# Will this change to a Trainium2 kernel pass its check?

The kernel runs 3 model parts in a row (stable3, qwenmoe, mobilellm) on the 8 cores of one Trainium2 chip. It is written with Tile and Bass and kept as a source tree under src/, which a build step joins into one file. The check builds it, runs it in the instruction-level simulator with the race detector on, and compares the outputs with a reference. The source before the change passes.

## The change

~~~diff
--- a/src/common/arena.py
+++ b/src/common/arena.py
@@ -15,7 +15,7 @@
     "r4": ([128, 48], F32), "gate4": ([128, 144], F32), "up4": ([128, 144], F32), "silu4": ([128, 144], F32), "hid4": ([128, 3, 48], BF16),
     "part4": ([48, 1152], BF16), "got4": ([48, 8, 144], BF16), "y2": ([48, 144], BF16), "out2": ([48, 1152], BF16),
     "got1": ([96, 2048], BF16), "ht2": ([128, 8, 192], BF16), "gotf": ([48, 8, 144], BF16), "gq": ([48, 1922], BF16),
-    "out0": ([96, 2048], BF16), "out0r": ([96, 512], BF16), "out1": ([96, 2048], BF16),
+    "out0": ([96, 2560], BF16), "out1": ([96, 1152], BF16), "out1b": ([96, 896], BF16),
 }
 ZONES = {
     "low": {
--- a/src/common/exchange.py
+++ b/src/common/exchange.py
@@ -3,8 +3,8 @@
 from concourse.replica_groups import get_cc_xor_peer_info
 from src.common.kit import CORES, F32
 LANDINGS = {
-    "y0 parts": ("got1",), "h2": ("ht2",), "y1 parts": ("gotf",), "qkv parts": ("gq",), "y1 row parts": ("got2",), "mix": ("mt_all",),
-    "rows": ("out0", "out1"), "h4": ("h4a", "h4b", "ss_all"), "rest parts": ("got_o",), "mlp parts": ("got4",), "rest rows": ("out0r",),
+    "y0 parts": ("got1",), "h2": ("ht2",), "y1 parts": ("gotf",), "qkv parts": ("gq",), "row parts": ("got2", "got_o"), "mix": ("mt_all",),
+    "h4": ("h4a", "h4b", "ss_all"), "rest parts": ("got2",), "rows": ("out0", "out1"), "mlp parts": ("got4",), "rest rows": ("out1b",),
     "y2 rows": ("out2",),
 }
 class Exchange:
@@ -25,11 +25,12 @@
         return self.cc.remote_dma_broadcast_einops(dst, src, remote_sem=self.came, **pattern)
     def expect(self, count, hold=False):
         self.cc.wait_inc(self.came, count, acquire=[t[:] for t in self.tensors], block_collective=hold)
-    def rows_to_owners(self, dst, src):
+    def rows_to_owners(self, *blocks):
         n = 0
-        for half in range(2):
-            rows = slice(48 * half, 48 * half + 48)
-            n += self.broadcast(dst[rows, :], src[rows, :], rearrange="R (S t) n -> S (R t) n", sizes={"t": 6})
+        for dst, src, a, b in blocks:
+            for half in range(2):
+                rows = slice(48 * half, 48 * half + 48)
+                n += self.broadcast(dst[rows, a:b], src[rows, a:b], rearrange="R (S t) n -> S (R t) n", sizes={"t": 6})
         self.expect(n)
     def features_to_owners(self, dst, src, width, hold=False):
         self.expect(self.broadcast(dst[:], src[0:48, 0:CORES * width], rearrange="R q (S n) -> S q R n", sizes={"n": width}), hold)
--- a/src/common/stream.py
+++ b/src/common/stream.py
@@ -11,16 +11,12 @@
     tensor: object = None
     ready: int = 0
     line: object = None
-    rank: int = 0
     after: int = -1
     dmas: list = field(default_factory=list)
 class Stream:
-    def __init__(self, kit, loads, late):
+    def __init__(self, kit, loads):
         self.kit, self.loads, self.issued, self.released = kit, loads, 0, 0
         self.by_name = {ld.name: ld for ld in loads}
-        self.order = [ld for ld in loads if ld.name not in late] + [self.by_name[n] for n in late]
-        for i, ld in enumerate(self.order):
-            ld.rank = i
         self.lines = [Line(kit.tc, f"load{i}") for i in range(SEMS)]
         for line in self.lines:
             kit.lines[line.name] = line
@@ -33,10 +29,7 @@
             if at + n > RING:
                 at = 0
             ld.tensor = self.kit.mem.put(f"w{i}", ld.shape, BF16, self.kit.mem.ring_at + at)
-            over = [self.loads[k].rank for k, (a, b) in enumerate(spans) if a < at + n and at < b]
-            if i >= SEMS:
-                over.append(self.loads[i - SEMS].rank)
-            ld.after = max(over, default=-1)
+            ld.after = max([i - SEMS] + [k for k, (a, b) in enumerate(spans) if a < at + n and at < b])
             spans.append((at, at + n))
             at += n
             ld.line, ld.dmas = self.lines[i % SEMS], ld.pieces(ld.tensor)
@@ -62,17 +55,16 @@
         ld.line.wait(engine, ld.ready)
         return ld.tensor
     def free(self, inst, name):
-        assert self.order[self.released].name == name, (name, self.order[self.released].name)
+        assert self.loads[self.released].name == name, (name, self.loads[self.released].name)
         self.released += 1
         self.freed.inc(inst)
     def count_of(self, name):
-        return self.by_name[name].rank + 1
+        return self.loads.index(self.by_name[name]) + 1
     def begin(self):
         self.first = self.released, self.issued
     def ends(self, sec):
         for i in range(self.first[0], self.released):
-            sec.ends(self.freed, i + 1, self.order[i].tensor)
-        for ld in self.loads[self.first[1]:self.issued]:
-            if ld.rank >= self.released:
-                sec.ends(ld.line, ld.ready, ld.tensor)
+            sec.ends(self.freed, i + 1, self.loads[i].tensor)
+        for ld in self.loads[max(self.released, self.first[1]):self.issued]:
+            sec.ends(ld.line, ld.ready, ld.tensor)
 
--- a/src/mobilellm/mlp.py
+++ b/src/mobilellm/mlp.py
@@ -13,7 +13,7 @@
     rstd = pool.inc(nc.gpsimd.tensor_tensor(out=st[:48, 51:52], in0=st[:48, 50:51], in1=mem["minus_half"][:48, 0:1], op=ALU.pow))
     pool.wait(nc.vector, rstd)
     return dve.inc(nc.vector.tensor_scalar(out=mem["rdiag"][:], in0=kit.c32["ident"][:48, 0:48], scalar1=st[:48, 51:52], scalar2=None, op0=ALU.mult))
-def run(kit, upto):
+def run(kit):
     nc, mem, stream = kit.nc, kit.mem, kit.stream
     pe, act, dve, freed = (kit.lines[n] for n in ("pe", "act", "dve", "freed"))
     r3 = mem["r4"][:].rearrange("p (o t) -> p o t", o=1).broadcast_to([128, HID, 48])
@@ -26,8 +26,6 @@
                     h = mem["h4a"][:, k, :] if k < 8 else mem["h4b"][:]
                     mm = nc.tensor.matmul(mem.bank[b][:, 48 * m:48 * m + 48], lhsT=w[:, k, 128 * m:128 * m + 128], rhs=h,
                                           start=k == 0, stop=k == TILES - 1)
-                    if m == k == 0 and name == "gate":
-                        stream.issue(upto, hold=(pe, pe.inc(mm)))
             stream.free(mm, f"mo_{name}")
             if name == "gate":
                 dve.wait(nc.tensor, diag)
--- a/src/schedule.py
+++ b/src/schedule.py
@@ -17,54 +17,53 @@
 def loads(ins):
     b = qwenmoe_config.loads_down(ins, "b", qwenmoe_config.B)
     return (stable3_config.loads(ins) + qwenmoe_config.loads_in(ins) + qwenmoe_config.loads_down(ins, "a", qwenmoe_config.A)
-            + b[:2] + mobilellm_config.loads_project(ins) + mobilellm_config.loads_past(ins, "k") + b[2:]
-            + mobilellm_config.loads_past(ins, "v") + stable3_rest.loads(ins) + mobilellm_config.loads_out(ins) + mobilellm_config.loads_mlp(ins))
-LATE = []
+            + stable3_rest.loads(ins) + mobilellm_config.loads_project(ins) + mobilellm_config.loads_past(ins, "k") + b[:2]
+            + mobilellm_config.loads_past(ins, "v") + b[2:] + mobilellm_config.loads_out(ins) + mobilellm_config.loads_mlp(ins))
 def run(tc, ins, outs):
     kit = Kit(tc, ins, outs)
     mem = kit.mem = Arena(kit.nc)
     kit.lines = {name: Line(tc, name) for name in ("xin", "tab", "vin", "small", "place", "pe", "act", "dve", "pool")}
     with mem.stack, tc.manual_schedule(engines={EngineType.Pool, EngineType.SP}), Exchange(kit) as x:
-        kit.stream = Stream(kit, loads(ins), LATE)
+        kit.stream = Stream(kit, loads(ins))
         consts.embed(kit)
         first_layer(kit, mem, x)
         second_layer(kit, mem, x)
         third_layer(kit, mem, x)
 def first_layer(kit, mem, x):
     stable3.run(kit, "qw_up31")
-    x.at("y0 parts").rows_to_owners(mem["got1"], mem["part1"])
+    x.at("y0 parts").rows_to_owners((mem["got1"], mem["part1"], 0, 2048))
 def second_layer(kit, mem, x):
     vectors.spread(kit)
     head.run(kit)
     x.at("h2").slots_to_all(mem["ht2"], mem["h2t"])
-    qwenmoe.run(kit, "mo_k")
+    qwenmoe.run(kit, "qw_down_b1")
     x.at("y1 parts").features_to_owners(mem["gotf"], mem["part2"], MINE)
-    qwenmoe.rest_begin(kit)
+    stable3_rest.run(kit)
 def third_layer(kit, mem, x):
     nc, outs = kit.nc, kit.outs
     project.run(kit, "mo_v")
     x.at("qkv parts").sequences_to_owners(mem["gq"], mem["pq"])
     keys.run(kit)
+    qwenmoe.rest_begin(kit)
+    attend.run(kit, "mo_gate")
+    x.at("row parts").rows_to_owners((mem["got2"], mem["part2"], 0, 1152), (mem["got_o"], mem["part_o"], 0, 512))
+    x.at("mix").slots_to_all(mem["mt_all"], mem["mt"])
     qwenmoe.rest_end(kit)
-    attend.run(kit, "mo_gate")
-    x.at("y1 row parts").rows_to_owners(mem["got2"], mem["part2"])
-    x.at("mix").slots_to_all(mem["mt_all"], mem["mt"])
-    stable3_rest.run(kit)
-    out.run(kit, "mo_up")
+    out.run(kit, "mo_down")
     x.at("h4").mine_to_all(mem["h4a"], mem["h4b"], mem["pay"], mem["ss_row"], mem["ss_all"])
     outputs.rows(kit, "y1a", "got2", 0, 3, 384, 5)
+    outputs.rows(kit, "y0r", "got_o", 0, 1, 512, 6)
+    mlp.run(kit)
+    x.at("rest parts").rows_to_owners((mem["got2"], mem["part2"], 1152, 2048))
+    x.at("rows").to_rank0(row_pieces(mem["out0"], mem["y0"], 4, 512) + row_pieces(mem["out0"], mem["y0r"], 1, 512, 2048)
+                          + row_pieces(mem["out1"], mem["y1a"], 3, 384))
+    x.at("mlp parts").features_to_owners(mem["got4"], mem["part4"], MINE)
+    nc.sync.dma_start(out=outs[0][:, :], in_=mem["out0"][:])
+    nc.sync.dma_start(out=outs[1][:, 0:1152], in_=mem["out1"][:])
     outputs.rows(kit, "y1b", "got2", 1152, 2, 448, 6)
-    mlp.run(kit, "mo_down")
-    x.at("rest parts").rows_to_owners(mem["got_o"], mem["part_o"])
-    x.at("rows").to_rank0(row_pieces(mem["out0"], mem["y0"], 4, 512) + row_pieces(mem["out1"], mem["y1a"], 3, 384)
-                          + row_pieces(mem["out1"], mem["y1b"], 2, 448, 1152))
-    nc.sync.dma_start(out=outs[0][:, 0:2048], in_=mem["out0"][:])
-    nc.sync.dma_start(out=outs[1][:, :], in_=mem["out1"][:])
-    x.at("mlp parts").features_to_owners(mem["got4"], mem["part4"], MINE)
-    outputs.rows(kit, "y0r", "got_o", 0, 1, 512, 6)
-    x.at("rest rows").to_rank0(row_pieces(mem["out0r"], mem["y0r"], 1, 512))
+    x.at("rest rows").to_rank0(row_pieces(mem["out1b"], mem["y1b"], 2, 448))
     finish.run(kit)
     x.at("y2 rows").to_rank0([(lambda r: mem["out2"][:, MINE * r:MINE * r + MINE], mem["y2"][:])])
-    nc.sync.dma_start(out=outs[0][:, 2048:], in_=mem["out0r"][:])
+    nc.sync.dma_start(out=outs[1][:, 1152:], in_=mem["out1b"][:])
     nc.sync.dma_start(out=outs[2][:, :], in_=mem["out2"][:])
 
--- a/src/stable3/layer.py
+++ b/src/stable3/layer.py
@@ -15,7 +15,7 @@
         kit.stream.issue("st_down3")
         std = norm.stats(kit)
         vectors.load(kit)
-        for name in ("out0", "out0r", "out1", "out2"):
+        for name in ("out0", "out1", "out1b", "out2"):
             sec.ends(pool, pool.inc(nc.gpsimd.memset(mem[name][:], 0.0)), mem[name])
         vec = norm.gains(kit)
         ready = norm.flip(kit, std, vec)
~~~

## Review

The diff removes rank and order from src/common/stream.py and the empty list LATE from src/schedule.py, so the waits on freed and the freed count are now read off the plain list of loads. The question for this file is how a load waits for the release of the slot it overwrites, and what free, begin and ends rely on.

~~~text
$ cat -n src/common/stream.py | sed -n '1,80p'
1	from dataclasses import dataclass, field
2	from src.common.arena import RING, size_of
3	from src.common.kit import BF16
4	from src.common.lines import Line
5	SEMS = 16
6	@dataclass
7	class Load:
8	    name: str
9	    shape: list
10	    pieces: object
11	    tensor: object = None
12	    ready: int = 0
13	    line: object = None
14	    rank: int = 0
15	    after: int = -1
16	    dmas: list = field(default_factory=list)
17	class Stream:
18	    def __init__(self, kit, loads, late):
19	        self.kit, self.loads, self.issued, self.released = kit, loads, 0, 0
20	        self.by_name = {ld.name: ld for ld in loads}
21	        self.order = [ld for ld in loads if ld.name not in late] + [self.by_name[n] for n in late]
22	        for i, ld in enumerate(self.order):
23	            ld.rank = i
24	        self.lines = [Line(kit.tc, f"load{i}") for i in range(SEMS)]
25	        for line in self.lines:
26	            kit.lines[line.name] = line
27	        self.freed = kit.lines["freed"] = Line(kit.tc, "freed")
28	        self.plan()
29	    def plan(self):
30	        at, spans, counts = 0, [], [0] * SEMS
31	        for i, ld in enumerate(self.loads):
32	            n = size_of(ld.shape, BF16)
33	            if at + n > RING:
34	                at = 0
35	            ld.tensor = self.kit.mem.put(f"w{i}", ld.shape, BF16, self.kit.mem.ring_at + at)
36	            over = [self.loads[k].rank for k, (a, b) in enumerate(spans) if a < at + n and at < b]
37	            if i >= SEMS:
38	                over.append(self.loads[i - SEMS].rank)
39	            ld.after = max(over, default=-1)
40	            spans.append((at, at + n))
41	            at += n
42	            ld.line, ld.dmas = self.lines[i % SEMS], ld.pieces(ld.tensor)
43	            counts[i % SEMS] += 16 * len(ld.dmas)
44	            ld.ready = counts[i % SEMS]
45	        for i in range(1, len(self.loads)):
46	            self.loads[i].after = max(self.loads[i].after, self.loads[i - 1].after)
47	    def issue(self, upto, hold=None):
48	        sync = self.kit.nc.sync
49	        if hold:
50	            hold[0].wait(sync, hold[1])
51	        last = self.loads.index(self.by_name[upto])
52	        while self.issued <= last:
53	            ld = self.loads[self.issued]
54	            if ld.after >= 0:
55	                self.freed.wait(sync, ld.after + 1)
56	            for dst, src in ld.dmas:
57	                count = ld.line.inc(sync.dma_start(out=dst, in_=src), 16)
58	            assert count == ld.ready
59	            self.issued += 1
60	    def wait(self, engine, name):
61	        ld = self.by_name[name]
62	        ld.line.wait(engine, ld.ready)
63	        return ld.tensor
64	    def free(self, inst, name):
65	        assert self.order[self.released].name == name, (name, self.order[self.released].name)
66	        self.released += 1
67	        self.freed.inc(inst)
68	    def count_of(self, name):
69	        return self.by_name[name].rank + 1
70	    def begin(self):
71	        self.first = self.released, self.issued
72	    def ends(self, sec):
73	        for i in range(self.first[0], self.released):
74	            sec.ends(self.freed, i + 1, self.order[i].tensor)
75	        for ld in self.loads[self.first[1]:self.issued]:
76	            if ld.rank >= self.released:
77	                sec.ends(ld.line, ld.ready, ld.tensor)
~~~

Lines 49 to 57 show that issue waits on sync for freed at after plus one, and line 65 asserts that releases follow the list order. The new run order in src/schedule.py moves the rest calls. Which lines of src name loads, free, issue, wait, begin and ends of the stream?

~~~text
$ grep -rnE 'stream\.|Load\(|sec\.begin|manual_schedule|hold=' src
src/qwenmoe/down.py:23:        w = stream.wait(nc.tensor, load)
src/qwenmoe/down.py:34:        stream.free(mm, load)
src/qwenmoe/down.py:45:            kit.lines["freed"].wait(eng, kit.stream.count_of(f"qw_down_{part}3"))
src/qwenmoe/experts.py:11:            w = stream.wait(nc.tensor, load)
src/qwenmoe/experts.py:19:            stream.free(mm, load)
src/qwenmoe/experts.py:27:    freed.wait(nc.scalar, kit.stream.count_of(f"qw_gate{e}1"))
src/qwenmoe/experts.py:34:    freed.wait(nc.vector, kit.stream.count_of(f"qw_up{e}1"))
src/qwenmoe/config.py:23:                out.append(Load(f"qw_{name}{e}{h}", [128, STEP, J * F], lambda t, src=src: [(t[:], src)]))
src/qwenmoe/config.py:34:        out.append(Load(f"qw_down_{part}{e}", [128, 3, end - first], pieces))
src/qwenmoe/layer.py:10:        kit.stream.issue(upto)
src/stable3/down.py:13:            w = stream.wait(nc.tensor, load)
src/stable3/down.py:21:            stream.free(mm, load)
src/stable3/down.py:30:            kit.lines["freed"].wait(eng, kit.stream.count_of("st_down3"))
src/stable3/config.py:17:            out.append(Load(f"st_{name}{c}", [128, J * F], lambda t, w=w: [(t[:], w)]))
src/stable3/config.py:21:        out.append(Load(f"st_down{d}", [128, PER_LOAD, MAIN], lambda t, src=src: [(t[:], src)]))
src/stable3/config.py:22:    out.append(Load("st_down3", [96, 1, MAIN], lambda t: [(t[:, 0, :], wd[768:864, 0:MAIN])]))
src/stable3/layer.py:15:        kit.stream.issue("st_down3")
src/stable3/layer.py:27:        kit.stream.issue(upto)
src/stable3/rest.py:8:    return [Load("st_rest", [128, 7, 512], lambda t: [(t[:, 0:6, :], src), (t[:96, 6, :], wd[768:864, MAIN:])])]
src/stable3/rest.py:13:        w = stream.wait(nc.tensor, "st_rest")
src/stable3/rest.py:18:        stream.free(mm, "st_rest")
src/stable3/rest.py:19:        freed.wait(nc.vector, stream.count_of("st_rest"))
src/stable3/gate_up.py:11:            w = stream.wait(nc.tensor, load)
src/stable3/gate_up.py:23:                    stream.free(mm, load)
src/stable3/gate_up.py:31:    freed.wait(nc.scalar, kit.stream.count_of("st_gate4"))
src/stable3/gate_up.py:41:            freed.wait(nc.vector, kit.stream.count_of("st_up4"))
src/mobilellm/config.py:24:    return [Load("mo_qkv", [128, 2, 1920], pieces)]
src/mobilellm/config.py:27:    return [Load(f"mo_{name}", [96, 36, 128], lambda t: [(t[:], src)])]
src/mobilellm/config.py:30:    return [Load("mo_o", [128, TILES, MINE], lambda t: [(t[:], src)])]
src/mobilellm/config.py:36:        out.append(Load(f"mo_{name}", [128, TILES, 384], lambda t, main=main, rest=rest: [(t[:, 0:8, :], main), (t[:, 8, :], rest)]))
src/mobilellm/config.py:38:    return out + [Load("mo_down", [128, HID, D], lambda t: [(t[:], wd)])]
src/mobilellm/mlp.py:23:            w = stream.wait(nc.tensor, f"mo_{name}")
src/mobilellm/mlp.py:30:                        stream.issue(upto, hold=(pe, pe.inc(mm)))
src/mobilellm/mlp.py:31:            stream.free(mm, f"mo_{name}")
src/mobilellm/mlp.py:39:            freed.wait(nc.vector, stream.count_of(f"mo_{name}"))
src/mobilellm/mlp.py:48:        w = stream.wait(nc.tensor, "mo_down")
src/mobilellm/mlp.py:56:        stream.free(mm, "mo_down")
src/mobilellm/mlp.py:61:                freed.wait(eng, stream.count_of("mo_down"))
src/mobilellm/project.py:15:        stream.issue(upto, hold=(pe, folded))
src/mobilellm/project.py:27:        w = stream.wait(nc.tensor, "mo_qkv")
(59 lines in all)
~~~

The grep, cut before its end, gave some of the sites where loads are released, among them src/stable3/rest.py lines 13 to 19, which waits for st_rest and frees it. The diff runs it right after x.at y1 parts. Which banks, tiles and waits does stable3_rest.run use?

~~~text
$ cat -n src/stable3/rest.py | sed -n '1,40p'
1	from src.common.lines import section
2	from src.common.stream import Load
3	from src.stable3.config import HID, MAIN
4	BANK = 3
5	def loads(ins):
6	    wd = ins["stable3_w_down"]
7	    src = wd[0:768, MAIN:].rearrange("(k p) n -> p k n", p=128)
8	    return [Load("st_rest", [128, 7, 512], lambda t: [(t[:, 0:6, :], src), (t[:96, 6, :], wd[768:864, MAIN:])])]
9	def run(kit):
10	    nc, mem, lines = kit.nc, kit.mem, kit.lines
11	    dve, freed, stream = lines["dve"], lines["freed"], kit.stream
12	    with section(kit, "st_rest") as sec:
13	        w = stream.wait(nc.tensor, "st_rest")
14	        ps = mem.bank[BANK][:96, :]
15	        nc.tensor.matmul(ps, lhsT=kit.c16["eighth"][:96, 0:96], rhs=mem["x_all"][:, MAIN:], start=True, stop=False)
16	        for i in range(7):
17	            mm = nc.tensor.matmul(ps, lhsT=mem["hid1"][:HID[i], i, :], rhs=w[:HID[i], i, :], start=False, stop=i == 6)
18	        stream.free(mm, "st_rest")
19	        freed.wait(nc.vector, stream.count_of("st_rest"))
20	        done = dve.inc(nc.vector.tensor_copy(out=mem["part_o"][:], in_=ps))
21	        for name in ("x_all", "hid1", "tab16", "part_o"):
22	            sec.ends(dve, done, mem[name])
23	        sec.ends(dve, done, mem.bank[BANK])
~~~

The stream grep pointed to src/qwenmoe/layer.py line 10, where run issues loads up to the name given, which the diff turns into qw_down_b1; rest_begin and rest_end are called on the same module in src/schedule.py. What do run, rest_begin and rest_end wait for, place and release?

~~~text
$ cat -n src/qwenmoe/layer.py | sed -n '1,60p'
1	from src.common.lines import section
2	from src.common.warm import warm
3	from src.qwenmoe import down, experts
4	from src.qwenmoe.config import A, B, DOWN_A, DOWN_B, EXPERTS
5	def run(kit, upto):
6	    nc, mem, lines = kit.nc, kit.mem, kit.lines
7	    with section(kit, "qwenmoe") as sec:
8	        for name in ("sparse", "kt"):
9	            sec.ends(lines["pool"], lines["pool"].inc(nc.gpsimd.memset(mem[name][:], 0.0)), mem[name])
10	        kit.stream.issue(upto)
11	        down.seed(kit, DOWN_A, A)
12	        read, hid = [(0, lines["dve"].entry)] * 2, [lines["dve"].entry]
13	        for e in range(EXPERTS):
14	            experts.matmuls(kit, e, [] if e < 2 else [(lines["act"], read[e][0]), (lines["dve"], read[e][1])])
15	            silu, done, shown = experts.hidden(kit, e, read[e][1], hid[e])
16	            read.append((silu, done))
17	            hid.append(shown)
18	        done = down.matmuls(kit, "a", DOWN_A, A, hid[1:])
19	        counts = down.store(kit, "a", DOWN_A, A, done, mem["part2"], 0)
20	        warm(kit, 7, 2)
21	        for line, count in counts.items():
22	            for name in ("ht2", "silu2", "tmp2", "hid2", "gates", "part2", "place", "y0"):
23	                sec.ends(line, count, mem[name])
24	            for b in range(7):
25	                sec.ends(line, count, mem.bank[b])
26	        for t in (mem["gain2"], mem["tab16"], mem.bank[7]):
27	            sec.ends(lines["act"], lines["act"].total, t)
28	def rest_begin(kit):
29	    mem, freed = kit.mem, kit.lines["freed"]
30	    with section(kit, "qw_rest_begin") as sec:
31	        down.seed(kit, DOWN_B, B)
32	        down.matmuls(kit, "b", DOWN_B, B, experts=(0, 1))
33	        for name in ("hid2", "place", "y0"):
34	            sec.ends(freed, freed.total, mem[name])
35	        for b in DOWN_B:
36	            sec.ends(freed, freed.total, mem.bank[b])
37	def rest_end(kit):
38	    mem = kit.mem
39	    with section(kit, "qw_rest_end") as sec:
40	        done = down.matmuls(kit, "b", DOWN_B, B, experts=(2, 3))
41	        counts = down.store(kit, "b", DOWN_B, B, done, mem["part2"], 1152)
42	        for line, count in counts.items():
43	            for name in ("hid2", "part2"):
44	                sec.ends(line, count, mem[name])
45	            for b in DOWN_B:
46	                sec.ends(line, count, mem.bank[b])
~~~

Lines 28 to 46 of src/qwenmoe/layer.py keep DOWN_B sums open from rest_begin to rest_end, and the diff now puts attend.run between them; st_rest overwrites bank 3. Open hazards are shared banks, shared SBUF bytes, and the landings of got2 and out1b. The question for src/common/arena.py, whose table the diff edits, is which offsets and zones hold these tiles.

~~~text
$ cat -n src/common/arena.py | sed -n '1,80p'
1	from contextlib import ExitStack
2	from src.common.consts import WIDTH
3	from src.common.kit import BF16, F32
4	FIXED = {
5	    "tab32": ([128, WIDTH], F32), "tab16": ([128, WIDTH], BF16), "place": ([128, 4, 96], BF16), "minus_half": ([128, 12], F32),
6	    "stat": ([128, 64], F32), "x_all": ([96, 2560], BF16), "vec_in": ([10, 512], BF16), "rows": ([4, 864], BF16), "gates_in": ([96, 3], BF16), "vec1f": ([128, 2, 20], F32),
7	    "hid1": ([128, 7, 96], BF16), "y0": ([128, 512], BF16), "gain2": ([128, 512], BF16), "gates": ([128, 3, 96], F32),
8	    "hid2": ([128, 12, 96], BF16), "part2": ([96, 2048], BF16), "part_o": ([96, 512], BF16),
9	    "got2": ([96, 2048], BF16), "got_o": ([96, 512], BF16), "y1a": ([96, 384], BF16), "y1b": ([64, 448], BF16), "y0r": ([32, 512], BF16),
10	    "xt": ([128, 2, 48], BF16), "xg": ([128, 2, 48], BF16), "sq3": ([128, 2, 48], F32), "ga": ([128, 2], F32), "turn": ([128, 128], BF16),
11	    "gm": ([128, 2], F32), "qk": ([128, 384], BF16), "v_new": ([32, 384], BF16), "qt": ([128, 3, 4, 6], BF16),
12	    "p": ([108, 193], F32), "pb": ([108, 193], BF16), "pt": ([96, 2, 108], BF16), "dg": ([108, 108], BF16), "pn": ([6, 108], BF16),
13	    "mt": ([128, 9, 6], BF16), "mt_all": ([128, 8, 54], BF16), "x2": ([128, 2, 48], F32), "sq4": ([128, 2, 48], F32), "pay": ([128, 2, 48], BF16),
14	    "ss_row": ([1, 48], F32), "ss_all": ([8, 48], F32), "h4a": ([128, 8, 48], BF16), "h4b": ([128, 48], BF16), "rdiag": ([48, 48], F32),
15	    "r4": ([128, 48], F32), "gate4": ([128, 144], F32), "up4": ([128, 144], F32), "silu4": ([128, 144], F32), "hid4": ([128, 3, 48], BF16),
16	    "part4": ([48, 1152], BF16), "got4": ([48, 8, 144], BF16), "y2": ([48, 144], BF16), "out2": ([48, 1152], BF16),
17	    "got1": ([96, 2048], BF16), "ht2": ([128, 8, 192], BF16), "gotf": ([48, 8, 144], BF16), "gq": ([48, 1922], BF16),
18	    "out0": ([96, 2048], BF16), "out0r": ([96, 512], BF16), "out1": ([96, 2048], BF16),
19	}
20	ZONES = {
21	    "low": {
22	        "z1": (0, [96, 2560], BF16), "ht1": (5120, [128, 20, 96], BF16), "silu1": (8960, [128, 672], F32), "part1": (11648, [96, 2048], BF16),
23	        "kt": (0, [128, 18, 194], BF16), "sparse": (7008, [128, 18 * 134], BF16), "pq": (11840, [48, 1922], BF16), 
24	    },
25	    "high": {
26	        "h2": (0, [128, 512], BF16), "h2t": (1024, [128, 16, 12], BF16), "turn_parts": (1408, [128, 2, 128], F32), "sq2": (2432, [128, 512], F32),
27	        "place32": (4480, [128, 4, 96], F32),
28	        "silu2": (0, [128, 2, 288], F32), "tmp2": (2304, [128, 288], F32),
29	    },
30	}
31	RING = 112 * 1024
32	def size_of(shape, dtype):
33	    n = 4 if dtype == F32 else 2
34	    for d in shape[1:]:
35	        n *= d
36	    return -(-n // 32) * 32
37	class Arena:
38	    def __init__(self, nc):
39	        self.nc, self.stack, self.t = nc, ExitStack(), {}
40	        self.start = -(-nc.sbuf_base // 32) * 32
41	        at = 0
42	        for name, (shape, dtype) in FIXED.items():
43	            self.put(name, shape, dtype, at)
44	            at += size_of(shape, dtype)
45	        for uses in ZONES.values():
46	            for name, (offset, shape, dtype) in uses.items():
47	                self.put(name, shape, dtype, at + offset)
48	            at += max(offset + size_of(shape, dtype) for offset, shape, dtype in uses.values())
49	        self.ring_at = at
50	        self.total = at + RING
51	        self.fence = self.stack.enter_context(nc.sbuf_tensor("arena", [128, self.total // 2], BF16))
52	        self.bank = [self.stack.enter_context(nc.psum_tensor(f"bank{i}", [128, 512], F32)) for i in range(8)]
53	    def put(self, name, shape, dtype, at):
54	        self.t[name] = self.nc.alloc_sbuf_tensor_at(name, shape, dtype, offset=self.start + at)
55	        return self.t[name]
56	    def __getitem__(self, name):
57	        return self.t[name]
~~~

Lines 41 to 44 of src/common/arena.py lay the FIXED tiles of lines 4 to 19 one after another, each on its own bytes, and out0, out1 and out1b take 9216 bytes as out0, out0r and out1 did; silu2 and tmp2 share zone high. Banks and landings stay open. The question for src/common/exchange.py is how at, expect and to_rank0 order a landing against earlier accesses to got2.

~~~text
$ cat -n src/common/exchange.py | sed -n '1,80p'
1	import concourse.bass as bass
2	from concourse.engine_type import EngineType
3	from concourse.replica_groups import get_cc_xor_peer_info
4	from src.common.kit import CORES, F32
5	LANDINGS = {
6	    "y0 parts": ("got1",), "h2": ("ht2",), "y1 parts": ("gotf",), "qkv parts": ("gq",), "y1 row parts": ("got2",), "mix": ("mt_all",),
7	    "rows": ("out0", "out1"), "h4": ("h4a", "h4b", "ss_all"), "rest parts": ("got_o",), "mlp parts": ("got4",), "rest rows": ("out0r",),
8	    "y2 rows": ("out2",),
9	}
10	class Exchange:
11	    def __init__(self, kit):
12	        self.kit, self.mem = kit, kit.mem
13	        names = dict.fromkeys(t for ts in LANDINGS.values() for t in ts)
14	        self.opened = kit.tc.collective(replica_groups=[list(range(CORES))], shared_outs=[kit.mem[t][:] for t in names], sems=len(LANDINGS))
15	    def __enter__(self):
16	        self.cc = self.opened.__enter__()
17	        self.sem = dict(zip(LANDINGS, self.cc.sems))
18	        return self
19	    def __exit__(self, *what):
20	        return self.opened.__exit__(*what)
21	    def at(self, name):
22	        self.came, self.tensors = self.sem[name], [self.mem[t] for t in LANDINGS[name]]
23	        return self
24	    def broadcast(self, dst, src, **pattern):
25	        return self.cc.remote_dma_broadcast_einops(dst, src, remote_sem=self.came, **pattern)
26	    def expect(self, count, hold=False):
27	        self.cc.wait_inc(self.came, count, acquire=[t[:] for t in self.tensors], block_collective=hold)
28	    def rows_to_owners(self, dst, src):
29	        n = 0
30	        for half in range(2):
31	            rows = slice(48 * half, 48 * half + 48)
32	            n += self.broadcast(dst[rows, :], src[rows, :], rearrange="R (S t) n -> S (R t) n", sizes={"t": 6})
33	        self.expect(n)
34	    def features_to_owners(self, dst, src, width, hold=False):
35	        self.expect(self.broadcast(dst[:], src[0:48, 0:CORES * width], rearrange="R q (S n) -> S q R n", sizes={"n": width}), hold)
36	    def sequences_to_owners(self, dst, src):
37	        self.expect(self.broadcast(dst[:].bitcast(F32), src[:].bitcast(F32), rearrange="R (S t) n -> S (R t) n", sizes={"t": 6}))
38	    def slots_to_all(self, dst, src):
39	        flat = src[:] if len(src.shape) == 2 else src[:].rearrange("p k t -> p (k t)")
40	        self.expect(self.broadcast(dst[:], flat, repeat="R p f -> S p R f"))
41	    def mine_to_all(self, slots, stack, pay, row, rows):
42	        n = self.broadcast(slots[:], pay[:, 0, :], repeat="R p f -> S p R f")
43	        n += self.broadcast(stack[:], pay[:16, 1, :], repeat="R q f -> S (R q) f")
44	        n += self.broadcast(rows[:], row[:], repeat="R o f -> S (R o) f")
45	        self.expect(n)
46	    def to_rank0(self, pieces):
47	        for arm in self.kit.tc.SwitchCoreId([EngineType.Pool], n=128):
48	            rank = arm.logical % CORES
49	            peer = get_cc_xor_peer_info(arm.logical, rank, node_id_4=arm.node_id_4)
50	            to = {"rid": peer.peer_routing_id, "pnc": peer.peer_pid, "write_sem": self.came.sem}
51	            moves = [([bass.Src(src)], [bass.Dst(place(rank), **to)]) for place, src in pieces]
52	            engines = [e for e in range(16) if peer.peer_dma_mask >> e & 1]
53	            hands = [moves[i::len(engines)] for i in range(min(len(engines), len(moves)))]
54	            self.cc.remote_dma_fused([bass.RemoteDMATransfer(pieces=hand, dma_engine_mask=1 << e) for e, hand in zip(engines, hands)])
55	            if rank == 0:
56	                come = [get_cc_xor_peer_info(arm.logical + r, r, node_id_4=arm.node_id_4).peer_dma_mask for r in range(CORES)]
57	                self.expect(sum(min(bin(m).count("1"), len(moves)) for m in come))
58	def row_pieces(out, src, blocks, width, first=0):
59	    def place(half, n):
60	        return lambda r: out[48 * half + 6 * r:48 * half + 6 * r + 6, first + width * n:first + width * n + width]
61	    return [(place(half, n), src[32 * n + 6 * half:32 * n + 6 * half + 6, 0:width]) for n in range(blocks) for half in range(2)]
~~~

Lines 21 to 33 of src/common/exchange.py take one semaphore per LANDINGS name and acquire whole tensors, so rest parts acquires all of got2. Still open: the got2 readers and the DOWN_B sums under attend.run. Which banks do the attend, keys, project, out, warm and down files in src use, and what does DOWN_B list?

~~~text
$ grep -rnE '\.bank\[|BANKS? *=|DOWN_[AB] *=|warm\(|^[A-Z_, ]*= *\(?[0-9], |^(SCORES|[A-Z]+) = [0-9]$|outputs\.rows\(' src
src/qwenmoe/down.py:15:        nc.tensor.matmul(mem.bank[banks[i]][:96, at:at + width], lhsT=mem["place"][:, n, :], rhs=mem["y0"][:, src:src + width],
src/qwenmoe/down.py:30:            mm = nc.tensor.matmul(mem.bank[banks[i]][:96, 0:width], lhsT=mem["hid2"][:HID[m], 3 * e + m, :],
src/qwenmoe/down.py:47:        counts[line] = line.inc(op(out=dst[:, a:a + width], in_=mem.bank[banks[i]][:96, 0:width]))
src/qwenmoe/experts.py:16:                        mm = nc.tensor.matmul(mem.bank[bank][:rows, 96 * m:96 * m + 96], lhsT=w[:, c % STEP, at:at + rows],
src/qwenmoe/experts.py:25:    g, u = mem.bank[GATE[e % 2]], mem.bank[UP[e % 2]]
src/qwenmoe/config.py:3:EXPERTS = 4
src/qwenmoe/config.py:4:J = 2
src/qwenmoe/config.py:8:GATE, UP = (0, 2), (1, 3)
src/qwenmoe/config.py:9:HALVES = 2
src/qwenmoe/config.py:13:DOWN_A, DOWN_B = (4, 5, 6), (5, 6)
src/qwenmoe/layer.py:20:        warm(kit, 7, 2)
src/qwenmoe/layer.py:25:                sec.ends(line, count, mem.bank[b])
src/qwenmoe/layer.py:26:        for t in (mem["gain2"], mem["tab16"], mem.bank[7]):
src/qwenmoe/layer.py:36:            sec.ends(freed, freed.total, mem.bank[b])
src/qwenmoe/layer.py:46:                sec.ends(line, count, mem.bank[b])
src/qwenmoe/head.py:3:FOLD, SUM, FLIP = (0, 1), 2, (3, 4)
src/qwenmoe/head.py:13:                mm = nc.tensor.matmul(mem.bank[b][32 * n:32 * n + 32, 0:256], lhsT=kit.c16["fold12"][:96, :], rhs=mem["got1"][:, at:at + 256],
src/qwenmoe/head.py:17:        left = dve.inc(nc.vector.tensor_copy(out=y0[:, 0:256], in_=mem.bank[FOLD[0]][:, 0:256]))
src/qwenmoe/head.py:19:        right = act.inc(nc.scalar.copy(out=y0[:, 256:512], in_=mem.bank[FOLD[1]][:, 0:256]))
src/qwenmoe/head.py:24:        summed = pe.inc(nc.tensor.matmul(mem.bank[SUM][:, 0:1], lhsT=kit.c32["same32"], rhs=st[:, 40:41], start=True, stop=True))
src/qwenmoe/head.py:26:        var = dve.inc(nc.vector.tensor_scalar(out=st[:, 41:42], in0=mem.bank[SUM][:, 0:1], scalar1=1.0 / 2048, scalar2=1e-6, op0=ALU.mult, op1=ALU.add))
src/qwenmoe/head.py:34:            ps = mem.bank[b][:].bitcast(BF16)
src/qwenmoe/head.py:42:            src = mem.bank[FLIP[half]][:].bitcast(BF16)[:, 0:256].rearrange("p (j n t) -> p j n t", j=2, n=4)[:, :, :, 0:12]
src/qwenmoe/head.py:50:                sec.ends(line, count, mem.bank[b])
src/stable3/down.py:5:        nc.tensor.matmul(mem.bank[b][:96, :], lhsT=kit.c16["eighth"][:96, 0:96], rhs=mem["x_all"][:, 512 * n:512 * n + 512],
src/stable3/down.py:16:            mm = nc.tensor.matmul(mem.bank[b][:96, :], lhsT=mem["hid1"][:HID[i], i, :], rhs=w[:HID[i], i % 2, 512 * n:512 * n + 512],
src/stable3/down.py:31:        line.inc(op(out=mem["part1"][:, 512 * n:512 * n + 512], in_=mem.bank[b][:96, :]))
src/stable3/norm.py:9:    ps = mem.bank[VEC][:].bitcast(BF16)
src/stable3/norm.py:39:        ps = mem.bank[FLIP[c % 4]][:].bitcast(BF16)
src/stable3/config.py:3:CHUNKS, J = 5, 4
src/stable3/config.py:6:GATE, UP = (0, 1), (2, 3)
src/stable3/config.py:7:FLIP = (4, 5, 6, 7)
src/stable3/config.py:8:VEC = 0
src/stable3/config.py:9:DOWN = (4, 5, 6, 7)
src/stable3/layer.py:32:                sec.ends(line, line.total, mem.bank[b])
src/stable3/rest.py:4:BANK = 3
src/stable3/rest.py:14:        ps = mem.bank[BANK][:96, :]
src/stable3/rest.py:23:        sec.ends(dve, done, mem.bank[BANK])
src/stable3/gate_up.py:4:    return mem.bank[banks[m // 4]][:HID[m], 96 * (m % 4):96 * (m % 4) + 96]
src/stable3/gate_up.py:36:        silu = act.inc(nc.scalar.activation(out=s[:rows, 96 * a:96 * b], in_=mem.bank[GATE[bank]][:rows, cols], func=ACT.Silu))
(109 lines in all)
~~~

DOWN_B is (5, 6) in src/qwenmoe/config.py line 13, and the list was cut before the mobilellm lines, so the attend side was not shown. Which bank numbers do the constants and bank lines of src/mobilellm give, above all for the attend and keys steps?

~~~text
$ grep -rnE 'bank\[|warm\(|^[A-Z][A-Z_0-9, ]* = ' src/mobilellm
src/mobilellm/config.py:2:D, MINE = 1152, 144
src/mobilellm/config.py:3:SEQ, GROUPS, HEADS, E = 6, 6, 3, 64
src/mobilellm/config.py:4:PAIRS = SEQ * GROUPS // 2
src/mobilellm/config.py:5:PITCH = 134
src/mobilellm/config.py:6:KEYS = 193
src/mobilellm/config.py:7:NEW = 96
src/mobilellm/config.py:8:TILES = 9
src/mobilellm/config.py:9:HID = 3
src/mobilellm/config.py:10:ROWS_MINE = [(0, 128), (128, 16)]
src/mobilellm/config.py:11:PROJECT = (0, 1, 2, 3, 4)
src/mobilellm/config.py:12:XT, SQ = 7, 7
src/mobilellm/config.py:13:SPARE = 4
src/mobilellm/config.py:14:KEY_FLIP = (0, 1)
src/mobilellm/mlp.py:5:GATE, UP, SUM, SCALE, DOWN = 0, 1, 2, 3, (4, 7, 2)
src/mobilellm/mlp.py:9:    total = pe.inc(nc.tensor.matmul(mem.bank[SUM][:48, 0:1], lhsT=mem["ss_all"][:], rhs=kit.c32["ones"][:8, 0:1], start=True, stop=True))
src/mobilellm/mlp.py:11:    var = dve.inc(nc.vector.tensor_scalar(out=st[:48, 50:51], in0=mem.bank[SUM][:48, 0:1], scalar1=1.0 / D, scalar2=1e-6, op0=ALU.mult, op1=ALU.add))
src/mobilellm/mlp.py:27:                    mm = nc.tensor.matmul(mem.bank[b][:, 48 * m:48 * m + 48], lhsT=w[:, k, 128 * m:128 * m + 128], rhs=h,
src/mobilellm/mlp.py:34:                spread = pe.inc(nc.tensor.matmul(mem.bank[SCALE][:, 0:48], lhsT=kit.c32["ones"][:48, :], rhs=mem["rdiag"][:], start=True, stop=True))
src/mobilellm/mlp.py:36:        dve.wait(nc.vector, dve.inc(nc.vector.tensor_copy(out=mem["r4"][:], in_=mem.bank[SCALE][:, 0:48])))
src/mobilellm/mlp.py:41:            scaled.append(dve.inc(nc.vector.tensor_tensor(out=out, in0=mem.bank[b][:, 0:144].rearrange("p (m t) -> p m t", m=HID), in1=r3, op=ALU.mult)))
src/mobilellm/mlp.py:47:        warm(kit, SPARE, 4)
src/mobilellm/mlp.py:53:                mm = nc.tensor.matmul(mem.bank[b][:48, 0:384], lhsT=mem["hid4"][:, m, :], rhs=w[:, m, 384 * c:384 * c + 384], start=m == 0, stop=m == HID - 1)
src/mobilellm/mlp.py:62:            line.inc(copy(out=mem["part4"][:, 384 * c:384 * c + 384], in_=mem.bank[DOWN[c]][:48, 0:384]))
src/mobilellm/mlp.py:67:                sec.ends(line, line.total, mem.bank[b])
src/mobilellm/project.py:12:                mm = nc.tensor.matmul(mem.bank[XT][:rows, 64 * i:64 * i + 48], lhsT=got[:, r, first:first + rows], rhs=kit.c16["ident"][:48, 0:48],
src/mobilellm/project.py:18:            copied = nc.vector.tensor_copy(out=xt[:rows, i, :], in_=mem.bank[XT][:rows, 64 * i:64 * i + 48])
src/mobilellm/project.py:26:        warm(kit, SPARE, 3)
src/mobilellm/project.py:34:                    mm = nc.tensor.matmul(mem.bank[SQ][:48, 0:1], lhsT=sq[:rows, i, :], rhs=kit.c32["ones"][:rows, 0:1], start=i == 0, stop=i == 1)
src/mobilellm/project.py:40:                mm = nc.tensor.matmul(mem.bank[b][:48, 0:384], lhsT=xg[:rows, i, :], rhs=rhs, start=i == 0, stop=i == 1)
src/mobilellm/project.py:47:                nc.vector.tensor_copy(out=pq[:, 1920:1922].bitcast(F32), in_=mem.bank[SQ][:48, 0:1])
src/mobilellm/project.py:53:            last = op(out=pq[:, 384 * c:384 * c + 384], in_=mem.bank[b][:48, 0:384])
src/mobilellm/project.py:60:                sec.ends(line, line.total, mem.bank[b])
src/mobilellm/finish.py:3:SUM = 0
src/mobilellm/finish.py:8:            nc.tensor.matmul(mem.bank[SUM][:48, first:first + rows], lhsT=mem["x2"][:rows, i, :], rhs=kit.c32["ident"][:rows, 0:rows],
src/mobilellm/finish.py:11:            mm = nc.tensor.matmul(mem.bank[SUM][:48, 0:144], lhsT=kit.c16["ident"][:48, 0:48], rhs=mem["got4"][:, r, :], start=False, stop=r == 7,
src/mobilellm/finish.py:14:        done = dve.inc(nc.vector.tensor_copy(out=mem["y2"][:], in_=mem.bank[SUM][:48, 0:144]))
src/mobilellm/finish.py:17:        sec.ends(dve, done, mem.bank[SUM])
src/mobilellm/attend.py:5:QK, V, SS, FLIP, ROT, SCORES, MIX, PN = (0, 3), 1, 2, 4, 7, 0, 2, 1
src/mobilellm/attend.py:15:            mm = nc.tensor.matmul(mem.bank[b][32 * c:32 * c + 32, 0:192], lhsT=fold, rhs=gq[:, at:at + 192], start=True, stop=True,
src/mobilellm/attend.py:20:    nc.tensor.matmul(mem.bank[SS][:32, 0:1], lhsT=kit.c32["fold6"][:48, 0:32], rhs=squares, start=True, stop=True)
(66 lines in all)
~~~

src/mobilellm/attend.py line 5 lists banks 0, 3, 1, 2, 4 and 7, not 5 or 6, so attend spares the open DOWN_B sums. The diff runs outputs.rows on y0r and y1a before mlp.run and y1b after rest parts. What does src/common/outputs.py, which src/schedule.py calls as outputs.rows, read from got2 and got_o, and which waits hold it?

~~~text
$ cat -n src/common/outputs.py | sed -n '1,40p'
1	from src.common.lines import section
2	def rows(kit, name, got, first, blocks, width, bank):
3	    nc, mem, pe, dve = kit.nc, kit.mem, kit.lines["pe"], kit.lines["dve"]
4	    with section(kit, f"rows_{name}") as sec:
5	        ps = mem.bank[bank]
6	        for n in range(blocks):
7	            at = first + width * n
8	            mm = nc.tensor.matmul(ps[32 * n:32 * n + 32, 0:width], lhsT=kit.c16["fold12"][:96, :], rhs=mem[got][:, at:at + width],
9	                                  start=True, stop=True, tile_position=(0, 32 * n))
10	        pe.wait(nc.vector, pe.inc(mm))
11	        done = dve.inc(nc.vector.tensor_copy(out=mem[name][:], in_=ps[:32 * blocks, 0:width]))
12	        for t in (mem[name], mem[got], mem["tab16"], ps):
13	            sec.ends(dve, done, t)
~~~

Lines 7 to 13 of src/common/outputs.py read got from column first onward, copy the bank on the vector engine and end got, bank and tile there. The section calls in these files rest on src/common/lines.py, named in their imports. How do section, wait, inc, entry and ends order one section against the next?

~~~text
$ grep -rnE '.*' src/common/lines.py
1:from contextlib import contextmanager
2:class Line:
3:    def __init__(self, tc, name):
4:        self.sem = tc.alloc_semaphore(name)
5:        self.name = name
6:        self.total = 0
7:        self.entry = 0
8:    def inc(self, inst, n=1):
9:        inst.then_inc(self.sem, n)
10:        self.total += n
11:        return self.total
12:    def wait(self, engine, count):
13:        engine.wait_ge(self.sem, max(0, count - self.entry))
14:class Section:
15:    def __init__(self):
16:        self.done = {}
17:    def ends(self, line, count, *tensors):
18:        self.done.setdefault((line.sem, count - line.entry), []).extend(t[:] for t in tensors)
19:@contextmanager
20:def section(kit, name):
21:    for line in kit.lines.values():
22:        line.entry = line.total
23:    kit.stream.begin()
24:    sec = Section()
25:    with kit.tc.tile_critical(name=name, done=sec.done):
26:        yield sec
27:        kit.stream.ends(sec)
28:        for line in kit.lines.values():
29:            if line.total > line.entry:
30:                sec.done.setdefault((line.sem, line.total - line.entry), [])
~~~

Section waits are relative to entry and lines 17 to 30 of src/common/lines.py hand the ends to Tile. New with the diff is got2 in two landings, row parts and rest parts. Which library lines define wait_inc, acquire, shared_outs and what a second acquire of one tensor means?

~~~text
$ grep -rnE 'def wait_inc|acquire: |acquire=|shared_outs|block_collective|acquire twice|acquired' lib/concourse
(library or docs, not printed)
~~~

The matches showed sites, among them lib/concourse/kernels/custom_comms/subchip_allgather.py lines 198 and 201, which acquire one tensor twice under two semaphores; the meaning was not shown. The mobilellm bank list stopped at attend.py line 20. Which banks, warm calls and issue does the rest of src/mobilellm/attend.py use while DOWN_B stays open?

~~~text
$ grep -rnE 'bank|warm|issue|section|part2|got2|hid2|stream|for b in' src/mobilellm/attend.py
2:from src.common.lines import section
3:from src.common.warm import warm
15:            mm = nc.tensor.matmul(mem.bank[b][32 * c:32 * c + 32, 0:192], lhsT=fold, rhs=gq[:, at:at + 192], start=True, stop=True,
18:    kit.stream.issue(upto, hold=(pe, folded[0]))
20:    nc.tensor.matmul(mem.bank[SS][:32, 0:1], lhsT=kit.c32["fold6"][:48, 0:32], rhs=squares, start=True, stop=True)
21:    summed = pe.inc(nc.tensor.matmul(mem.bank[SS][:108, 1:2], lhsT=kit.c32["rows18"][:48, :], rhs=squares, start=True, stop=True))
22:    v_folded = pe.inc(nc.tensor.matmul(mem.bank[V][0:32, 0:384], lhsT=fold, rhs=gq[:, 1536:1920], start=True, stop=True))
24:    left = dve.inc(nc.vector.tensor_copy(out=qk[:, 0:192], in_=mem.bank[QK[0]][:, 0:192]))
26:    right = act.inc(nc.scalar.copy(out=qk[:, 192:384], in_=mem.bank[QK[1]][:, 0:192]))
28:    nc.vector.tensor_scalar(out=st[:32, 44:45], in0=mem.bank[SS][:32, 0:1], scalar1=1.0 / 1152, scalar2=1e-6, op0=ALU.mult, op1=ALU.add)
29:    var = dve.inc(nc.vector.tensor_scalar(out=st[:108, 45:46], in0=mem.bank[SS][:108, 1:2], scalar1=1.0 / 1152, scalar2=1e-6, op0=ALU.mult, op1=ALU.add))
34:    ps = mem.bank[FLIP][:].bitcast(BF16)
42:    turned = pe.inc(nc.tensor.matmul(mem.bank[ROT][:, 0:72], lhsT=mem["turn"][:], rhs=mem["qt"][:].rearrange("p j c b -> p (j c b)"), start=True, stop=True))
43:    rot = mem.bank[ROT][:, 0:72].rearrange("p (j c b) -> p j c b", j=3, c=4)
56:    act.inc(nc.scalar.activation(out=mem["v_new"][:], in_=mem.bank[V][0:32, 0:384], func=ACT.Copy, scale=st[0:32, 46:47]))
64:    sc = mem.bank[SCORES]
68:    warm(kit, ROT, 5)
82:    ps = mem.bank[FLIP][:].bitcast(BF16)
87:    spread = pe.inc(nc.tensor.matmul(mem.bank[PN][:SEQ, 0:108], lhsT=kit.c16["own6"][:108, :], rhs=mem["dg"][:], start=True, stop=True))
91:    b = act.inc(nc.scalar.copy(out=mem["pn"][:], in_=mem.bank[PN][:SEQ, 0:108]))
94:    nc, mem, stream = kit.nc, kit.mem, kit.stream
96:    v = stream.wait(nc.tensor, "mo_v")
98:    ps = mem.bank[MIX]
112:    stream.free(mm, "mo_v")
117:        kit.lines["freed"].wait(eng, stream.count_of("mo_v"))
124:    with section(kit, "mo_attend") as sec:
130:            for b in (0, 1, 2, 3, 4, 7):
131:                sec.ends(line, done, mem.bank[b])
~~~

The printed lines of attend.py use banks 0, 1, 2, 3, 4 and 7 and warm only bank 7, so the open DOWN_B sums in banks 5 and 6 survive attend. Left open are the second acquire of got2 and whether the libraries limit the four sends of row parts.

## Verdict

1. The change reorders the loads, runs st_rest early, places attend between rest_begin and rest_end, and splits the sends of part2.
2. Banks: the open sums stand in DOWN_B, (5, 6), config.py 13. st_rest uses bank 3 (rest.py 4) before rest_begin. attend.py 131 ends banks 0, 1, 2, 3, 4 and 7, and line 68 warms ROT, bank 7. After rest_end, y0r and y1b share bank 6, and outputs.rows ends it each time (line 13). Closed.
3. Bytes: arena.py 41 to 44 lays FIXED tiles apart, which covers x_all, hid1, part_o, hid2, place, y0 and got2. Closed.
4. Releases: the new list and the new run order agree, as stream.py 65 demands: a, st_rest, mo_qkv, mo_k, b0, b1, mo_v, b2, b3. That keys frees mo_k was not read; likely. Issue waits on freed (line 55); the loads waited for are likely qwenmoe ones, released in or before the issuing section. Ring sizes were not all read, so a blocked queue weighs as small but open.
5. Landings: row parts fills got2 columns 0 to 1152, rest parts columns 1152 to 2048, each on its own semaphore (exchange.py 17). rest_end writes part2 from 1152 on, apart from the columns being sent; y1a reads below 1152, y1b above, after rest parts acquires got2. The second acquire has a library precedent, but its code was not read: the largest open risk, likely harmless.

Forecast: passes.

## The check

~~~text
tile_stack_stable3_qwenmoe_mobilellm.py: 30 modules, 1297 lines
Relative error of output 0 in the simulator: 3.066e-03
Relative error of output 1 in the simulator: 4.716e-03
Relative error of output 2 in the simulator: 6.289e-03
1 passed
~~~

## What the pass rests on

The changed kernel passed, so the two landings of got2 under separate semaphores work. The choice on which the change rests most is likely the acquire of got2 for rest parts or the bank choice for the open sums. Which lines of lib/concourse/tile.py state what wait_inc orders through acquire?

~~~text
$ grep -rnE 'def wait_inc|acquire' lib/concourse/tile.py
(library or docs, not printed)
~~~

The grep pointed to lib/concourse/tile.py, where wait_inc begins at line 727 with its text on acquire at lines 739 to 755. What do those lines say of accesses to a buffer named in acquire, and of other instructions that wait too?

~~~text
$ cat -n lib/concourse/tile.py | sed -n '727,806p'
(library or docs, not printed)
~~~

By lines 739 to 742 of lib/concourse/tile.py, when acquire names a buffer that peers wrote, a core holds back its own later reads and writes of that buffer until the arrivals; the docstring lists other waiters as well. Does check.log show when rows_y1b runs against mlp and the rest parts arrivals?

~~~text
$ grep -rnE 'y1b|mlp|got2|rest|time|ns' check.log
(not printed)
~~~

The time of rows_y1b against the arrivals is unknown. Lines 766 to 770 of lib/concourse/tile.py also name a crossbar transpose, if it is scheduled after the call, among the waiters. What does the check report when rest parts acquires got_o in place of got2?

The acquire of got2 for rest parts makes later reads of got2 wait until the peers' columns 1152 to 2048 have arrived. The acquire for row parts covers just the earlier landing, on another semaphore. With got_o named instead, the rows_y1b matmuls in src/common/outputs.py read got2 from column 1152 on with no wait for these arrivals. They should read bytes that no peer has yet written, or race with the remote writes if those come first.

~~~diff
--- a/src/common/exchange.py
+++ b/src/common/exchange.py
@@ -4,7 +4,7 @@
 from src.common.kit import CORES, F32
 LANDINGS = {
     "y0 parts": ("got1",), "h2": ("ht2",), "y1 parts": ("gotf",), "qkv parts": ("gq",), "row parts": ("got2", "got_o"), "mix": ("mt_all",),
-    "h4": ("h4a", "h4b", "ss_all"), "rest parts": ("got2",), "rows": ("out0", "out1"), "mlp parts": ("got4",), "rest rows": ("out1b",),
+    "h4": ("h4a", "h4b", "ss_all"), "rest parts": ("got_o",), "rows": ("out0", "out1"), "mlp parts": ("got4",), "rest rows": ("out1b",),
     "y2 rows": ("out2",),
 }
 class Exchange:
~~~

Bad read: a rows_y1b matmul likely reads uninitialized bytes of got2 from column 1152 on, before the arrivals; if the arrivals come first, the race detector should report a RaceCondition on got2 instead.

~~~text
tile_stack_stable3_qwenmoe_mobilellm.py: 30 modules, 1297 lines
E   concourse.bass_interp.WorkerRaceCondition: Worker process crashed during simulation: 1 (exit code 1), 2 (exit code 1), 3 (exit code 1), 4 (exit code 1), 5 (exit code 1), 6 (exit code 1), 7 (exit code 1), 8 (exit code 1)
E   Worker 1 raised bass_rust.RaceCondition: Multi-core race on timed_kernel/got2_111: prior op issued by core 0, current op issued by core 0 (detected on core 0)
E   READ(timed_kernel/got2_111) without proper synchronization with prior op WRITE(timed_kernel/got2_111) that updates collective_7_88 to 2, but this READ only waited on collective_7_88 >= 0.
E   Prior Instruction I-2030 :  PL RemoteDMABroadcastHostgenTriggerAnt wait:S[DMAHOSTGEN2_88]>=48 out=[dt.bfloat16@timed_kernel/got2_111_set+1152:[[2048, 48], [1, 896]]] in=[dt.bfloat16@timed_kernel/part2_109_set+1152:[[2048, 48], [1, 896]]] contiguous_bytes=1792 remote_sem=117 remote_sem_name=collective_7_88 local_sem_update=SyncUpdate(sync_type='semaphore', id=141, ant_name='DMAHOSTGEN2_88', update_mode='sem-add-imm', update_value=16, update_reg=None) src_stride_d=1572864 src_stride_i=262144 src_stride_j=0 dst_stride_s=1572864 dst_stride_i=262144 dst_stride_j=0 dim_i=6 dim_j=1 dst_shared=False cce=0 cce_dtype=0 replica_group_size=8 port_peer_only=False  layer=timed_kernel
E   Current Instruction I-2184 :  PE Matmult wait:S[DMAHOSTGEN2_88]>=64 out=[dt.float32@bank6_set:[[512, 32], [1, 448]]] in=[dt.bfloat16@timed_kernel/got2_111_set+1152:[[2048, 96], [1, 448]], dt.bfloat16@timed_kernel/tab16_95_set+480:[[1010, 96], [1, 32]]] start_tensor_calc=True stop_tensor_calc=True tile_size=(128, 32) tile_position=(0, 0)  layer=timed_kernel
E   Prior WRITE AP: PhysicalAccessPattern(ap=[[2048, 6], [1, 896]], offset=1152, dtype=dt.bfloat16, dynamic_ap_info=None, memref='timed_kernel/got2_111', memsetref='timed_kernel/got2_111_set', shape_register=None, bass_ap=None)
E   Current READ AP: PhysicalAccessPattern(ap=[[2048, 96], [1, 448]], offset=1152, dtype=dt.bfloat16, dynamic_ap_info=None, memref='timed_kernel/got2_111', memsetref='timed_kernel/got2_111_set', shape_register=None, bass_ap=None)
E   Shadow view of prior WRITE:1847
E   Shadow view of current READ:1971
E   Prior Instruction Traceback:
E     File "test_sim_stack_stable3_qwenmoe_mobilellm.py", line 1161, in test_tile_stack_stable3_qwenmoe_mobilellm
E       _rtest()
E     File "test_sim_stack_stable3_qwenmoe_mobilellm.py", line 867, in test_tile_stack_stable3_qwenmoe_mobilellm
E       _ret = tile_stack_stable3_qwenmoe_mobilellm_kernel(tc, ins, outs)
E     File "src/main.py:6, in tile_stack_stable3_qwenmoe_mobilellm_kernel
E       schedule__run(tc, ins, outs)
E     File "src/schedule.py:31, in schedule__run
E       schedule__third_layer(kit, mem, x)
E     File "src/schedule.py:57, in schedule__third_layer
E       x.at("rest parts").rows_to_owners((mem["got2"], mem["part2"], 1152, 2048))
E     File "src/common/exchange.py:33, in rows_to_owners
E       n += self.broadcast(dst[rows, a:b], src[rows, a:b], rearrange="R (S t) n -> S (R t) n", sizes={"t": 6})
E     File "src/common/exchange.py:25, in broadcast
E       return self.cc.remote_dma_broadcast_einops(dst, src, remote_sem=self.came, **pattern)
E     File "concourse/tile.py", line 989, in remote_dma_broadcast_einops
E     File "concourse/bass.py", line 830, in remote_dma_broadcast_einops
E   Current Instruction Traceback:
E     File "test_sim_stack_stable3_qwenmoe_mobilellm.py", line 1161, in test_tile_stack_stable3_qwenmoe_mobilellm
E       _rtest()
E     File "test_sim_stack_stable3_qwenmoe_mobilellm.py", line 867, in test_tile_stack_stable3_qwenmoe_mobilellm
E       _ret = tile_stack_stable3_qwenmoe_mobilellm_kernel(tc, ins, outs)
E     File "src/main.py:6, in tile_stack_stable3_qwenmoe_mobilellm_kernel
E       schedule__run(tc, ins, outs)
E     File "src/schedule.py:31, in schedule__run
E       schedule__third_layer(kit, mem, x)
E     File "src/schedule.py:63, in schedule__third_layer
E       common_outputs__rows(kit, "y1b", "got2", 1152, 2, 448, 6)
E     File "src/common/outputs.py:8, in common_outputs__rows
E       mm = nc.tensor.matmul(ps[32 * n:32 * n + 32, 0:width], lhsT=kit.c16["fold12"][:96, :], rhs=mem[got][:, at:at + width],
E   caused by RuntimeError: in instruction I-2184: OpDebugInfo(OpDebugInfoData { op_name: None, tensorizer_id: None, filename: Some("tile_stack_stable3_qwenmoe_mobilellm.py"), lineno: Some(346), bass_funcname: Some("common_outputs__rows"), kernel_name: Some("test_tile_stack_stable3_qwenmoe_mobilellm:timed_kernel"), 
E   (The other workers' errors are in this exception's `raised`, and on stderr.)
1 failed
~~~

## Why

In the changed kernel got2 takes two landings, "row parts" in columns 0 to 1152 and "rest parts" in columns 1152 to 2048, each on its own semaphore. LANDINGS in src/common/exchange.py names got2 for both, expect passes it to acquire, and the check passed. With only the "rest parts" entry changed to got_o, a rows_y1b matmul raised RaceCondition on got2: the write updates collective_7_88 to 2, while the read waited on >= 0. No run isolates the bank choice or the order of the loads.

The try's forecast held an uninitialized read likelier than a race; the report is a race, with the remote write as the prior operation.

The kernel held, before and after the change, where each landing's acquire named its destination tiles, and failed where the one for "rest parts" named another tile.

Read before the verdict: src/common/stream.py:1-80, src/stable3/rest.py:1-40, src/qwenmoe/layer.py:1-60, src/common/arena.py:1-80, src/common/exchange.py:1-80, src/common/outputs.py:1-40.
